# Will this change to a Trainium2 kernel pass its check?

The kernel runs 3 model parts in a row (vitl, musicgen, llama1b) on the 8 cores of one Trainium2 chip. It is written with Tile and Bass and kept as a source tree under src/, which a build step joins into one file. The check builds it, runs it in the instruction-level simulator with the race detector on, and compares the outputs with a reference. The source before the change passes.

## The change

~~~diff
--- a/src/common/arena.py
+++ b/src/common/arena.py
@@ -31,7 +31,7 @@
 _work, _top = _ends(_w, WORK)
 PLAN |= _work
 PLAN["vitl_entry"] = PLAN["llama_down"]
-PLAN["vitl_rows"] = (PLAN["vitl_wq"][0], PLAN["vitl_wo"][1])
+PLAN["vitl_rows"] = (PLAN["llama_down"][0] + 6 * KB, PLAN["llama_down"][0] + 14 * KB)
 PLAN["mg_rows"] = (PLAN["mg_wq"][0], PLAN["mg_wo"][1])
 PLAN["llama_hid"] = (PLAN["vitl_up"][0], PLAN["vitl_down"][1])
 assert BASE + _top <= END, BASE + _top - END
--- a/src/common/consts.py
+++ b/src/common/consts.py
@@ -20,10 +20,11 @@
     nc = k.nc
     g, v = nc.gpsimd, nc.vector
     with k.section("consts") as s:
+        s.dve(v.memset(c.zero[:], 0.0))
+        s.ends(s.dve, c.zero)
         s.pool(g.memset(c.ident[:], 1.0))
         s.pool(g.memset(c.mask[:], 0.0))
         s.pool(g.memset(c.power[:], -0.5))
-        s.dve(v.memset(c.zero[:], 0.0))
         s.pool(g.memset(c.ones[:], 1.0))
         s.pool(g.memset(c.dummy[:], 0.0))
         n = s.pool(g.memset(c.odd[:], 0.0))
@@ -44,7 +45,7 @@
             n = s.dve(v.tensor_copy(out=c.odd[:, t, 48 * t : 48 * t + 48], in_=c.ident[0:TILE, 1:TILE:2]))
         v.wait_ge(s.dve.sem, n)
         s.dve(v.tensor_scalar(out=c.odd8[:], in0=c.odd[:], scalar1=0.125, scalar2=None, op0=A.mult))
-        s.rest(*c.all())
+        s.rest(*(t for t in c.all() if t is not c.zero))
 def preload(k, func):
     with k.section("table") as s:
         s.act(k.nc.scalar.activation(out=k.consts.dummy[:, 1:2], in_=k.consts.dummy[:, 0:1], func=func))
--- a/src/common/fold.py
+++ b/src/common/fold.py
@@ -19,8 +19,8 @@
             if more is None:
                 s.dve(nc.vector.tensor_copy(out=out[:], in_=src))
             else:
-                s.dve(nc.vector.tensor_tensor(out=out[:], in0=src, in1=vec[more], op=A.add))
-                s.rest(vec.wide)
+                s.dve(nc.vector.tensor_tensor(out=out[:], in0=src, in1=more, op=A.add))
+                s.rest(*k.tensors_of(more))
             s.ends(s.dve, out)
         s.rest(bank)
 def scale(k, name, weights, vec, gain):
--- a/src/common/vectors.py
+++ b/src/common/vectors.py
@@ -22,6 +22,30 @@
         return self.raw[:, self.at[name]]
 def over_channels(src):
     return src.rearrange("(p j) -> p j", j=8)
-def one_each(src):
-    return src.rearrange("(p o) -> p o", o=1)
+class Columns:
+    def __init__(self, k, layer, spec):
+        self.k, self.layer, self.spec = k, layer, spec
+        width = sum(src.shape[1] for _, src in spec)
+        self.row = k.arena.place("vitl_entry", f"{layer}_row", [1, width], BF16)
+        self.wide = k.arena.place("const", f"{layer}_columns", [128, width // 128], F32)
+        self.at, n = {}, 0
+        for name, src in spec:
+            self.at[name] = slice(n, n + src.shape[1])
+            n += src.shape[1]
+    def load(self, engine):
+        for name, src in self.spec:
+            engine.dma_start(out=self.row[:, self.at[name]], in_=src)
+    def spread(self, bank):
+        k, nc = self.k, self.k.nc
+        n = self.wide.shape[1]
+        with k.section(f"{self.layer}_columns") as s:
+            for i in range(n):
+                ins = nc.tensor.matmul(k.banks[bank][:, i : i + 1], lhsT=self.row[:, 128 * i : 128 * i + 128], rhs=k.consts.ones[:, 0:1], start=True, stop=True)
+            p = s.pe(ins)
+            nc.vector.wait_ge(s.pe.sem, p)
+            s.dve(nc.vector.tensor_copy(out=self.wide[:], in_=k.banks[bank][:, 0:n]))
+            s.rest(self.row, self.wide, k.consts.ones, k.banks[bank])
+    def __getitem__(self, name):
+        at = self.at[name]
+        return self.wide[:, at.start // 128 : at.stop // 128]
 
--- a/src/schedule.py
+++ b/src/schedule.py
@@ -48,9 +48,9 @@
     fold.products(k, "vitl_fold", [vitl_mlp.products(v)], 3)
     v.vec.widen()
     fold.biases(k, "vitl_fold_out", [vitl_mlp.products(v)], 3)
+    vitl_mlp.prepare(k, v)
     vitl_own.after_attention(k, v, 0)
     x.normed(first)
-    vitl_mlp.prepare(k, v)
     fold.products(k, "mg_fold", mg_prepare.products(m), 2)
     m.vec.widen()
     fold.biases(k, "mg_fold_out", mg_prepare.products(m), 2)
@@ -83,7 +83,7 @@
     mg_prepare.source(k, m)
     mg_prepare.later(k, m)
     mg_attn.rows(k, m, 1)
-    k.stream.pump(llama[6:9], "llama_load6", behind=[first.norm])
+    k.stream.pump(llama[6:8], "llama_load6", behind=[first.norm])
     mg_cross.rows(k, m, 0)
     mg_attn.mix(k, m, 1)
     x.scatter_half(second)
@@ -95,8 +95,8 @@
     mg_own.after_cross(k, m, 0)
     x.normed(first)
     mg_cross.rows(k, m, 1)
-    k.stream.pump(llama[9:12], "llama_load9", behind=[first.norm])
     store(k, outs[0], 1, second.rows)
+    k.stream.pump(llama[8:12], "llama_load8", behind=[first.norm])
     mg_mlp.up(k, m, 0)
     mg_cross.mix(k, m, 1)
     x.scatter_half(second)
@@ -128,8 +128,9 @@
     for q in (0, 1):
         k.nc.sync.dma_start(out=outs[2][:, 1024 * q : 1024 * q + 1024], in_=l.all[:, q, :])
 def enter(k, v, m, l, llama):
+    vitl_enter.load(k, v)
     v.first.load(k.nc.scalar)
-    vitl_enter.load(k, v)
+    v.cols.load(k.nc.scalar)
     consts.build(k)
     k.stream.pump(v.loads(), "vitl_load")
     v.vec.load(k.nc.scalar)
@@ -141,6 +142,7 @@
     l.vec.load(k.nc.gpsimd)
     v.first.widen()
     vitl_enter.flip(k, v)
+    v.cols.spread(7)
     vitl_enter.heads(k, v, 0)
     vitl_enter.heads(k, v, 1)
 
--- a/src/vitl/attn.py
+++ b/src/vitl/attn.py
@@ -8,6 +8,6 @@
 def mix(k, p, h):
     w = k.half[h]
     with k.section(f"vitl_mix{h}") as s:
-        mix_half(k, s, w, lambda t: [(k.half[c // 2].v[:, c % 2, :], 96) for c in range(4)], p.wo, p.first["bv"])
-        s.rest(*w.probs, *k.flipT, *(k.half[i].v for i in (0, 1)), w.mixT, p.wo, p.first.wide, k.consts.ident, *k.banks.half(h))
+        mix_half(k, s, w, lambda t: [(k.half[c // 2].v[:, c % 2, :], 96) for c in range(4)], p.wo, p.cols["bv"])
+        s.rest(*w.probs, *k.flipT, *(k.half[i].v for i in (0, 1)), w.mixT, p.wo, p.cols.wide, k.consts.ident, *k.banks.half(h))
 
--- a/src/vitl/enter.py
+++ b/src/vitl/enter.py
@@ -4,7 +4,7 @@
 from src.common.warm import warm
 from src.common.project import q_and_k, values
 from src.vitl.config import EPS
-WARM = (10, 4, 4)
+WARM = (9, 3, 3)
 DVE_TILES = 5
 def load(k, p):
     for c in range(3):
@@ -52,7 +52,7 @@
     w = k.half[h]
     with k.section(f"vitl_heads{h}") as s:
         hT = lambda j: p.hT[:, j, 192 * h : 192 * h + 192]
-        q_and_k(k, s, w, hT, p.wq, p.wk, p.first["bq"], p.first["bk"])
+        q_and_k(k, s, w, hT, p.wq, p.wk, p.cols["bq"], p.cols["bk"])
         values(k, s, w, hT, p.wv)
-        s.rest(w.qT, w.kT, w.v, p.hT, p.wq, p.wk, p.wv, p.first.wide, k.banks.of(h, 0, 1), k.banks.of(h, 1, 1))
+        s.rest(w.qT, w.kT, w.v, p.hT, p.wq, p.wk, p.wv, p.cols.wide, k.banks.of(h, 0, 1), k.banks.of(h, 1, 1))
 
--- a/src/vitl/mlp.py
+++ b/src/vitl/mlp.py
@@ -5,7 +5,7 @@
 from src.vitl.config import GATE
 WARM = (8, 0)
 def products(p):
-    return [p.up], p.vec, "b_m", p.bup, "bup"
+    return [p.up], p.vec, "b_m", p.bup, p.cols["bup"]
 def prepare(k, p):
     with k.section("vitl_gate_bias") as s:
         s.dve(k.nc.vector.tensor_scalar(out=p.bgate[:], in0=p.bup[:], scalar1=GATE, scalar2=None, op0=A.mult))
--- a/src/vitl/plan.py
+++ b/src/vitl/plan.py
@@ -1,6 +1,6 @@
 from src.common.norm import Moments
 from src.common.ops import BF16, F32, OWN
-from src.common.vectors import Vectors, one_each, over_channels
+from src.common.vectors import Columns, Vectors, over_channels
 class Plan:
     def __init__(self, k):
         a, ins = k.arena, k.ins
@@ -17,9 +17,10 @@
         self.bo, self.bdown = entry("vitl_bo", [1, 1024]), entry("vitl_bdown", [1, 1024])
         self.gate = [a.place("flipT", f"vitl_gate{t}", [128, 192], F32, at=1536 * t) for t in (0, 1)]
         self.moments = [Moments(k, "vitl_entry", f"mx{c}") for c in range(3)]
-        c, e = over_channels, one_each
-        self.first = Vectors(k, "vitl", [("g_a", c(i["g_a"][:])), ("b_a", c(i["b_a"][:])), ("bq", e(i["b_q"][:])), ("bk", e(i["b_k"][:])), ("bv", e(i["b_v"][:]))])
-        self.vec = Vectors(k, "vitl_m", [("g_m", c(i["g_m"][:])), ("b_m", c(i["b_m"][:])), ("bup", i["b_up"][:].rearrange("(m p) -> p m", p=128))])
+        c = over_channels
+        self.first = Vectors(k, "vitl", [("g_a", c(i["g_a"][:])), ("b_a", c(i["b_a"][:]))])
+        self.vec = Vectors(k, "vitl_m", [("g_m", c(i["g_m"][:])), ("b_m", c(i["b_m"][:]))])
+        self.cols = Columns(k, "vitl", [(n, i[b][:].unsqueeze(0)) for n, b in (("bq", "b_q"), ("bk", "b_k"), ("bv", "b_v"), ("bup", "b_up"))])
         self.bup = a.place("const", "vitl_up_bias", [128, 4], F32)
         self.bgate = a.place("const", "vitl_gate_bias", [128, 4], F32)
     def loads(self):
~~~

## Review

The change moves vitl_rows inside llama_down, adds a Columns tile in vitl_entry, and reorders loads. What does src/common/arena.py say of the placement of regions and of PLAN entries?

~~~text
$ cat -n src/common/arena.py | sed -n '1,80p'
1	from src.common.ops import BF16, F32
2	SIZE = {BF16: 2, F32: 4}
3	BASE, END = 16512, 229344
4	KB = 1024
5	WEIGHTS = {
6	    "vitl_wq": 2 * KB, "vitl_wk": 2 * KB, "vitl_wv": 2 * KB, "vitl_wo": 2 * KB,
7	    "vitl_up": 8 * KB, "vitl_down": 8 * KB,
8	    "mg_wq": 2 * KB, "mg_wk": 2 * KB, "mg_wv": 2 * KB, "mg_wo": 2 * KB,
9	    "mg_cq": 2 * KB, "mg_ck": 1536, "mg_cv": 1536, "mg_co": 2 * KB,
10	    "mg_up": 8 * KB, "mg_down": 8 * KB,
11	    "llama_gate": 32 * KB, "llama_up": 32 * KB, "llama_down": 32 * KB,
12	}
13	WORK = {
14	    "norm": 4 * 2 * KB,
15	    "hT": 2 * 3 * KB,
16	    "send": 4 * 2 * KB,
17	    "recv": 4 * 2 * KB,
18	    "probs": 4 * 1536,
19	    "flipT": 2 * 1536,
20	    "heads": 3840,
21	    "own": 4 * 2 * KB,
22	    "const": 4 * KB,
23	}
24	def _ends(start, sizes):
25	    out = {}
26	    for name, size in sizes.items():
27	        out[name] = (start, start + size)
28	        start += size
29	    return out, start
30	PLAN, _w = _ends(0, WEIGHTS)
31	_work, _top = _ends(_w, WORK)
32	PLAN |= _work
33	PLAN["vitl_entry"] = PLAN["llama_down"]
34	PLAN["vitl_rows"] = (PLAN["vitl_wq"][0], PLAN["vitl_wo"][1])
35	PLAN["mg_rows"] = (PLAN["mg_wq"][0], PLAN["mg_wo"][1])
36	PLAN["llama_hid"] = (PLAN["vitl_up"][0], PLAN["vitl_down"][1])
37	assert BASE + _top <= END, BASE + _top - END
38	class Arena:
39	    def __init__(self, nc):
40	        self.nc, self.used = nc, {}
41	    def place(self, region, name, shape, dtype, at=None):
42	        lo, hi = PLAN[region]
43	        size = SIZE[dtype]
44	        for n in shape[1:]:
45	            size *= n
46	        if at is None:
47	            at = self.used.get(region, 0)
48	            self.used[region] = at + (size + 31) // 32 * 32
49	        assert lo + at + size <= hi, (region, name, at, size, hi - lo)
50	        return self.nc.alloc_sbuf_tensor_at(name, list(shape), dtype, offset=BASE + lo + at)
~~~

The arena lines show place() advances a per-region offset rounded to 32 bytes, with llama_down 32 KB long. Which lines in src place tiles, and in which regions, so that the residents of vitl_entry and vitl_rows are known?

~~~text
$ grep -rnE 'place\(|Moments\(|Vectors\(|vitl_rows|vitl_entry' src
src/vitl/attn.py:5:    with k.section(f"vitl_rows{h}") as s:
src/vitl/plan.py:8:        self.wq, self.wk, self.wv = (a.place(f"vitl_{n}", f"vitl_{n}", [128, 8, 128], BF16) for n in ("wq", "wk", "wv"))
src/vitl/plan.py:9:        self.wo = a.place("vitl_wo", "vitl_wo", [128, 1024], BF16)
src/vitl/plan.py:10:        self.up = a.place("vitl_up", "vitl_up", [128, 8, 512], BF16)
src/vitl/plan.py:11:        self.down = a.place("vitl_down", "vitl_down", [128, 4, 1024], BF16)
src/vitl/plan.py:12:        entry = lambda name, shape, dtype=BF16: a.place("vitl_entry", name, shape, dtype)
src/vitl/plan.py:18:        self.gate = [a.place("flipT", f"vitl_gate{t}", [128, 192], F32, at=1536 * t) for t in (0, 1)]
src/vitl/plan.py:19:        self.moments = [Moments(k, "vitl_entry", f"mx{c}") for c in range(3)]
src/vitl/plan.py:21:        self.first = Vectors(k, "vitl", [("g_a", c(i["g_a"][:])), ("b_a", c(i["b_a"][:])), ("bq", e(i["b_q"][:])), ("bk", e(i["b_k"][:])), ("bv", e(i["b_v"][:]))])
src/vitl/plan.py:22:        self.vec = Vectors(k, "vitl_m", [("g_m", c(i["g_m"][:])), ("b_m", c(i["b_m"][:])), ("bup", i["b_up"][:].rearrange("(m p) -> p m", p=128))])
src/vitl/plan.py:23:        self.bup = a.place("const", "vitl_up_bias", [128, 4], F32)
src/vitl/plan.py:24:        self.bgate = a.place("const", "vitl_gate_bias", [128, 4], F32)
src/musicgen/plan.py:7:        self.wq, self.wk, self.wv, self.cq = (a.place(f"mg_{n}", f"mg_{n}", [128, 8, 128], BF16) for n in ("wq", "wk", "wv", "cq"))
src/musicgen/plan.py:8:        self.ck, self.cv = (a.place(f"mg_{n}", f"mg_{n}", [128, 6, 128], BF16) for n in ("ck", "cv"))
src/musicgen/plan.py:9:        self.wo, self.co = (a.place(f"mg_{n}", f"mg_{n}", [128, 1024], BF16) for n in ("wo", "co"))
src/musicgen/plan.py:10:        self.up = a.place("mg_up", "mg_up", [128, 8, 512], BF16)
src/musicgen/plan.py:11:        self.down = a.place("mg_down", "mg_down", [128, 4, 1024], BF16)
src/musicgen/plan.py:12:        self.mem = a.place("vitl_entry", "mem", [128, 768], BF16)
src/musicgen/plan.py:13:        self.memT = a.place("vitl_entry", "memT", [128, 6, 128], BF16)
src/musicgen/plan.py:14:        self.kT = a.place("heads", "mem_kT", [128, 128], BF16)
src/musicgen/plan.py:15:        self.v = a.place("heads", "mem_v", [128, 128], BF16)
src/musicgen/plan.py:16:        self.bias = a.place("const", "mg_bias", [128, 3], F32)
src/musicgen/plan.py:17:        self.cbias = a.place("const", "mg_cbias", [128, 1], F32)
src/musicgen/plan.py:18:        self.ubias = a.place("const", "mg_ubias", [128, 4], F32)
src/musicgen/plan.py:19:        self.zero = a.place("const", "mg_zero", [128, 1], F32)
src/musicgen/plan.py:21:        self.vec = Vectors(k, "mg", [(n, over_channels(self.ins[n][:])) for n in names])
src/schedule.py:34:    k.flipT = [k.arena.place("flipT", f"flipT{t}", [128, 768], BF16) for t in (0, 1)]
src/common/norm.py:4:        self.raw = k.arena.place(region, f"{name}_raw", [128, 2, 6], F32)
src/common/norm.py:5:        self.mv = k.arena.place(region, f"{name}_mv", [128, 2], F32)
src/common/norm.py:6:        self.rs = k.arena.place(region, f"{name}_rs", [128, 2], F32)
src/common/arena.py:33:PLAN["vitl_entry"] = PLAN["llama_down"]
src/common/arena.py:34:PLAN["vitl_rows"] = (PLAN["vitl_wq"][0], PLAN["vitl_wo"][1])
src/common/arena.py:41:    def place(self, region, name, shape, dtype, at=None):
src/common/work.py:6:        tiles = lambda region, name: [place(region, f"{name}{2 * h + t}", [TILE, 1024], BF16, at=(2 * h + t) * 2048) for t in (0, 1)]
src/common/work.py:8:        self.rows = place("vitl_rows", f"vitl_rows{h}", [TILE, 2, 1024], BF16)
src/common/work.py:9:        self.rows1 = place("mg_rows", f"mg_rows{h}", [TILE, 2, 1024], BF16)
src/common/work.py:10:        self.norm = place("norm", f"norm{h}", [TILE, 2, 1024], BF16)
src/common/work.py:11:        self.hT = place("hT", f"hT{h}", [128, 8, HALF], BF16)
src/common/work.py:12:        self.qT = place("heads", f"qT{h}", [128, HALF], BF16)
src/common/work.py:13:        self.kT = place("heads", f"kT{h}", [128, HALF], BF16)
(73 lines in all)
~~~

How does src/schedule.py order the folds and the first llama chunks?

~~~text
$ cat -n src/schedule.py | sed -n '1,80p'
1	import concourse.bass as bass
2	from concourse import mybir
3	from src.common import consts, fold
4	from src.common.core import Core
5	from src.common.exchange import Exchange
6	from src.common.ops import BF16, F
7	from src.common.stream import Stream
8	from src.common.work import Half
9	from src.llama1b import down as llama_down
10	from src.llama1b import gate as llama_gate
11	from src.llama1b import rows as llama_rows
12	from src.llama1b.plan import Plan as LlamaPlan
13	from src.musicgen import attn as mg_attn
14	from src.musicgen import cross as mg_cross
15	from src.musicgen import mlp as mg_mlp
16	from src.musicgen import own as mg_own
17	from src.musicgen import prepare as mg_prepare
18	from src.musicgen.plan import Plan as MgPlan
19	from src.vitl import attn as vitl_attn
20	from src.vitl import enter as vitl_enter
21	from src.vitl import mlp as vitl_mlp
22	from src.vitl import own as vitl_own
23	from src.vitl.plan import Plan as VitlPlan
24	E = mybir.EngineType
25	def store(k, out, h, rows):
26	    for t in (0, 1):
27	        at = 96 * (2 * h + t)
28	        k.nc.sync.dma_start(out=out[at : at + 96, :], in_=rows[:, t, :])
29	def run(tc, ins, outs):
30	    k = Core(tc, ins, outs)
31	    k.ds = bass.ds
32	    k.stream = Stream(k)
33	    k.half = [Half(k, h) for h in (0, 1)]
34	    k.flipT = [k.arena.place("flipT", f"flipT{t}", [128, 768], BF16) for t in (0, 1)]
35	    v, m, l = VitlPlan(k), MgPlan(k), LlamaPlan(k)
36	    k.x = Exchange(k, [t for w in k.half for t in (*w.recv, w.norm, w.rows, w.rows1)])
37	    with tc.manual_schedule(engines={E.Activation, E.DVE, E.Pool, E.SP}):
38	        stages(k, v, m, l, outs)
39	    k.x.close()
40	def stages(k, v, m, l, outs):
41	    first, second = k.half
42	    x, llama = k.x, l.loads()
43	    enter(k, v, m, l, llama)
44	    vitl_attn.rows(k, v, 0)
45	    vitl_attn.mix(k, v, 0)
46	    x.scatter_half(first)
47	    vitl_attn.rows(k, v, 1)
48	    fold.products(k, "vitl_fold", [vitl_mlp.products(v)], 3)
49	    v.vec.widen()
50	    fold.biases(k, "vitl_fold_out", [vitl_mlp.products(v)], 3)
51	    vitl_own.after_attention(k, v, 0)
52	    x.normed(first)
53	    vitl_mlp.prepare(k, v)
54	    fold.products(k, "mg_fold", mg_prepare.products(m), 2)
55	    m.vec.widen()
56	    fold.biases(k, "mg_fold_out", mg_prepare.products(m), 2)
57	    vitl_attn.mix(k, v, 1)
58	    x.scatter_half(second)
59	    consts.preload(k, F.Sigmoid)
60	    k.stream.pump(llama[0:3], "llama_load0", behind=[first.norm])
61	    vitl_mlp.up(k, v, 0)
62	    vitl_own.after_attention(k, v, 1)
63	    x.normed(second)
64	    vitl_mlp.down(k, v, 0)
65	    x.scatter_half(first)
66	    vitl_own.result(k, v, 0)
67	    x.normed(first)
68	    x.result(first, first.rows, 6)
69	    mg_prepare.heads(k, m)
70	    vitl_mlp.up(k, v, 1)
71	    consts.preload(k, F.Exp)
72	    k.stream.pump(llama[3:6], "llama_load3", behind=[first.norm])
73	    mg_attn.rows(k, m, 0)
74	    vitl_mlp.down(k, v, 1)
75	    x.scatter_half(second)
76	    mg_attn.mix(k, m, 0)
77	    x.scatter_half(first)
78	    vitl_own.result(k, v, 1)
79	    x.normed(second)
80	    x.result(second, second.rows, 6)
~~~

The placement grep named vitl_entry users (vitl moments, mem, memT) and src/common/work.py for vitl_rows; schedule lines 40-80 place vitl_mlp.prepare and the first llama pumps. What follows in stages and enter around the moved pumps?

~~~text
$ cat -n src/schedule.py | sed -n '80,150p'
80	    x.result(second, second.rows, 6)
81	    mg_own.after_attention(k, m, 0)
82	    x.normed(first)
83	    mg_prepare.source(k, m)
84	    mg_prepare.later(k, m)
85	    mg_attn.rows(k, m, 1)
86	    k.stream.pump(llama[6:9], "llama_load6", behind=[first.norm])
87	    mg_cross.rows(k, m, 0)
88	    mg_attn.mix(k, m, 1)
89	    x.scatter_half(second)
90	    mg_cross.mix(k, m, 0)
91	    x.scatter_half(first)
92	    mg_own.after_attention(k, m, 1)
93	    x.normed(second)
94	    store(k, outs[0], 0, first.rows)
95	    mg_own.after_cross(k, m, 0)
96	    x.normed(first)
97	    mg_cross.rows(k, m, 1)
98	    k.stream.pump(llama[9:12], "llama_load9", behind=[first.norm])
99	    store(k, outs[0], 1, second.rows)
100	    mg_mlp.up(k, m, 0)
101	    mg_cross.mix(k, m, 1)
102	    x.scatter_half(second)
103	    mg_mlp.down(k, m, 0)
104	    x.scatter_half(first)
105	    mg_own.after_cross(k, m, 1)
106	    x.normed(second)
107	    l.vec.widen()
108	    mg_own.result(k, m, 0)
109	    x.result(first, first.rows1, 4)
110	    mg_mlp.up(k, m, 1)
111	    consts.preload(k, F.Silu)
112	    llama_rows.flip(k, l)
113	    mg_mlp.down(k, m, 1)
114	    x.scatter_half(second)
115	    llama_rows.pick(k, l)
116	    store(k, outs[1], 0, first.rows1)
117	    llama_rows.scale(k, l)
118	    llama_gate.gate(k, l)
119	    mg_own.result(k, m, 1)
120	    x.result(second, second.rows1, 4)
121	    store(k, outs[1], 1, second.rows1)
122	    for q in (0, 1):
123	        llama_down.down(k, l, q)
124	        x.scatter(q, l.send[q], l.recv[q])
125	    for q in (0, 1):
126	        llama_down.own(k, l, q)
127	        x.gather(6 + q, l.y[q][:], l.all[:, q, :])
128	    for q in (0, 1):
129	        k.nc.sync.dma_start(out=outs[2][:, 1024 * q : 1024 * q + 1024], in_=l.all[:, q, :])
130	def enter(k, v, m, l, llama):
131	    v.first.load(k.nc.scalar)
132	    vitl_enter.load(k, v)
133	    consts.build(k)
134	    k.stream.pump(v.loads(), "vitl_load")
135	    v.vec.load(k.nc.scalar)
136	    k.stream.pump(m.loads(), "mg_load")
137	    consts.preload(k, F.Exp)
138	    vitl_enter.norm(k, v)
139	    vitl_enter.load_own(k, v)
140	    m.vec.load(k.nc.gpsimd)
141	    l.vec.load(k.nc.gpsimd)
142	    v.first.widen()
143	    vitl_enter.flip(k, v)
144	    vitl_enter.heads(k, v, 0)
145	    vitl_enter.heads(k, v, 1)
~~~

Which tiles does src/vitl/plan.py put in vitl_entry, and with which shapes and sizes?

~~~text
$ cat -n src/vitl/plan.py | sed -n '1,40p'
1	from src.common.norm import Moments
2	from src.common.ops import BF16, F32, OWN
3	from src.common.vectors import Vectors, one_each, over_channels
4	class Plan:
5	    def __init__(self, k):
6	        a, ins = k.arena, k.ins
7	        i = self.ins = {n.removeprefix("vitl_"): ins[n] for n in ins if n.startswith("vitl_")}
8	        self.wq, self.wk, self.wv = (a.place(f"vitl_{n}", f"vitl_{n}", [128, 8, 128], BF16) for n in ("wq", "wk", "wv"))
9	        self.wo = a.place("vitl_wo", "vitl_wo", [128, 1024], BF16)
10	        self.up = a.place("vitl_up", "vitl_up", [128, 8, 512], BF16)
11	        self.down = a.place("vitl_down", "vitl_down", [128, 4, 1024], BF16)
12	        entry = lambda name, shape, dtype=BF16: a.place("vitl_entry", name, shape, dtype)
13	        self.x = [entry(f"x{c}", [128, 1024]) for c in range(3)]
14	        self.n = [entry(f"xn{c}", [128, 1024]) for c in range(3)]
15	        self.hT = entry("xT", [128, 8, 384])
16	        self.xown = [entry(f"xown{h}", [OWN, 1024]) for h in (0, 1)]
17	        self.bo, self.bdown = entry("vitl_bo", [1, 1024]), entry("vitl_bdown", [1, 1024])
18	        self.gate = [a.place("flipT", f"vitl_gate{t}", [128, 192], F32, at=1536 * t) for t in (0, 1)]
19	        self.moments = [Moments(k, "vitl_entry", f"mx{c}") for c in range(3)]
20	        c, e = over_channels, one_each
21	        self.first = Vectors(k, "vitl", [("g_a", c(i["g_a"][:])), ("b_a", c(i["b_a"][:])), ("bq", e(i["b_q"][:])), ("bk", e(i["b_k"][:])), ("bv", e(i["b_v"][:]))])
22	        self.vec = Vectors(k, "vitl_m", [("g_m", c(i["g_m"][:])), ("b_m", c(i["b_m"][:])), ("bup", i["b_up"][:].rearrange("(m p) -> p m", p=128))])
23	        self.bup = a.place("const", "vitl_up_bias", [128, 4], F32)
24	        self.bgate = a.place("const", "vitl_gate_bias", [128, 4], F32)
25	    def loads(self):
26	        i = self.ins
27	        t = lambda n: i[n][:, :].rearrange("(p j) e -> p j e", j=8)
28	        return [(self.wk, t("w_k")), (self.wq, t("w_q")), (self.wv, t("w_v")), (self.wo, i["w_o"][:, :]), (self.up, t("w_up")),
29	                (self.bo, i["b_o"][:].unsqueeze(0)), (self.down, i["w_down"][:, :].rearrange("(m p) e -> p m e", p=128)),
30	                (self.bdown, i["b_down"][:].unsqueeze(0))]
~~~

In vitl_entry, x 6 KB, xn 6 KB, xT 6 KB come first, so vitl_rows at 6-14 KB falls on xn and xT. Hazards: that overlap, bank 7, shifted semaphore sets, zero's early end, fold's bup. How does src/common/core.py define section, rest, ends and tensors_of, which the change to constants and fold relies on?

~~~text
$ cat -n src/common/core.py | sed -n '1,80p'
1	from concourse import mybir
2	from src.common.arena import Arena
3	from src.common.banks import Banks
4	ENGINES = ("pe", "act", "dve", "pool", "sp")
5	SETS = 8
6	class Count:
7	    def __init__(self, sem):
8	        self.sem, self.n = sem, 0
9	    def __call__(self, ins, by=1):
10	        ins.then_inc(self.sem, by)
11	        self.n += by
12	        return self.n
13	class Section:
14	    def __init__(self, core, name):
15	        self.core, self.name, self.done, self.others = core, name, {}, []
16	        turn = core.turn % SETS
17	        core.turn += 1
18	        self.pe, self.act, self.dve, self.pool, self.sp = (Count(s) for s in core.sets[turn])
19	    def __enter__(self):
20	        self.guard = self.core.tc.tile_critical(name=self.name, done=self.done)
21	        self.guard.__enter__()
22	        return self
23	    def ends(self, count, *tensors):
24	        self.done.setdefault((count.sem, count.n), []).extend(t[:] for t in tensors)
25	    def rest(self, *tensors):
26	        self.others += [t[:] for t in tensors]
27	    def __exit__(self, *exc):
28	        for count in (self.pe, self.act, self.dve, self.pool, self.sp):
29	            if count.n:
30	                self.done.setdefault((count.sem, count.n), []).extend(self.others)
31	        return self.guard.__exit__(*exc)
32	class Core:
33	    def __init__(self, tc, ins, outs):
34	        self.tc, self.nc, self.ins, self.outs = tc, tc.nc, ins, outs
35	        self.arena, self.banks = Arena(tc.nc), Banks(tc.nc)
36	        self.sets = [[tc.alloc_semaphore(f"s{i}_{e}") for e in ENGINES] for i in range(SETS)]
37	        self.turn = 0
38	    def section(self, name):
39	        return Section(self, name)
40	    def tensors_of(self, *views, but=()):
41	        found = {v.tensor.name: v.tensor for v in (x[:] for x in views)}
42	        for t in but:
43	            found.pop(t[:].tensor.name, None)
44	        return list(found.values())
~~~

When can a remote core write vitl_rows through src/common/exchange.py, now that it lies on xn and xT?

~~~text
$ cat -n src/common/exchange.py | sed -n '1,80p'
1	GROUP = [list(range(8))]
2	SLOTS = 8
3	class Exchange:
4	    def __init__(self, core, outs):
5	        self.core = core
6	        self.guard = core.tc.collective(replica_groups=GROUP, sems=SLOTS, shared_outs=[o[:] for o in outs])
7	        self.cc = self.guard.__enter__()
8	    def close(self):
9	        self.guard.__exit__(None, None, None)
10	    def _arrives(self, slot, inc, out):
11	        self.cc.wait_inc(self.cc.sems[slot], inc, acquire=[out[:]])
12	    def scatter(self, slot, part, out, rows=12):
13	        inc = self.cc.remote_dma_broadcast_einops(
14	            out[:], part[:], remote_sem=self.cc.sems[slot], rearrange="R (S i) f -> S (R i) f", sizes={"i": rows})
15	        self._arrives(slot, inc, out)
16	    def gather(self, slot, rows, out):
17	        inc = self.cc.remote_dma_broadcast_einops(
18	            out, rows, remote_sem=self.cc.sems[slot], repeat="R i f -> S (R i) f")
19	        self._arrives(slot, inc, out)
20	    def scatter_half(self, w):
21	        for t in (0, 1):
22	            self.scatter(2 * w.h + t, w.send[t], w.recv[t])
23	    def gather_half(self, slot, w, rows, out):
24	        inc = self.cc.remote_dma_broadcast_einops(
25	            out[:], rows[:], remote_sem=self.cc.sems[slot + w.h], repeat="R (t i) f -> S (R i) t f", sizes={"t": 2})
26	        self._arrives(slot + w.h, inc, out)
27	    def normed(self, w):
28	        self.gather_half(4, w, w.yn, w.norm)
29	    def result(self, w, out, slot):
30	        self.gather_half(slot, w, w.top, out)
~~~

What is the order of llama loads in src/llama1b/plan.py, and which entries of the list are the down pieces?

~~~text
$ cat -n src/llama1b/plan.py | sed -n '1,40p'
1	from src.common.ops import BF16, F32
2	from src.common.vectors import Vectors, over_channels
3	from src.llama1b.config import ROWS
4	class Plan:
5	    def __init__(self, k):
6	        a, ins = k.arena, k.ins
7	        self.ins = {n.removeprefix("llama1b_"): ins[n] for n in ins if n.startswith("llama1b_")}
8	        pieces = lambda n, shape: [a.place(f"llama_{n}", f"llama_{n}{i}", shape, BF16, at=8192 * i) for i in range(4)]
9	        self.gate, self.up, self.down = pieces("gate", [128, 4, 1024]), pieces("up", [128, 4, 1024]), pieces("down", [128, 2, 2048])
10	        hid = lambda name, shape, dtype=BF16: a.place("llama_hid", f"l_{name}", shape, dtype)
11	        self.hT = hid("hT", [128, 16, ROWS])
12	        self.hid = hid("hid", [ROWS, 1024])
13	        self.hidT = hid("hidT", [128, 8, ROWS])
14	        self.act = hid("act", [ROWS, 1024], F32)
15	        self.picked = hid("picked", [ROWS, 1024])
16	        self.y = [a.place("probs", f"l_y{q}", [12, 1024], BF16, at=0) if q == 0 else hid("y1", [12, 1024]) for q in (0, 1)]
17	        self.scale = a.place("const", "l_scale", [ROWS, 4], F32)
18	        w = k.half[0]
19	        self.rows, self.send, self.recv, self.all = w.rows1, w.send, w.recv, w.norm
20	        g = self.ins["g_m"]
21	        self.vec = Vectors(k, "llama", [("g0", over_channels(g[0:1024])), ("g1", over_channels(g[1024:2048]))])
22	    def wide(self, name):
23	        w = self.ins[name]
24	        for half in (0, 1):
25	            rows = w[1024 * half : 1024 * half + 1024, :].rearrange("(p j) e -> p j e", j=8)
26	            for q in (0, 4):
27	                yield rows[:, q : q + 4, :]
28	    def loads(self):
29	        rows = self.ins["w_down"][:, :].rearrange("(m p) e -> p m e", p=128)
30	        both = [x for pair in zip(zip(self.gate, self.wide("w_gate")), zip(self.up, self.wide("w_up"))) for x in pair]
31	        return both + [(t, rows[:, 2 * i : 2 * i + 2, :]) for i, t in enumerate(self.down)]
~~~

Llama loads are gate and up interleaved, entries 8 to 11 being down; vitl_rows and llama_down pieces 0 and 1 overlap. Reuse of semaphores stays open. Which lines in docs speak of done and tile_critical?

~~~text
$ grep -rnE 'tile_critical|done=' docs
(library or docs, not printed)
~~~

The docs grep pointed to docs/trainium-docs/programming-models/02-tile.md lines 118-160. What do they require of done values and shared memory?

~~~text
$ cat -n docs/trainium-docs/programming-models/02-tile.md | sed -n '133,166p'
(library or docs, not printed)
~~~

For sections with done=, 02-tile.md says that tensors placed by alloc_sbuf_tensor_at on shared bytes under different names count as aliases, whose accesses Tile orders in ordinary code and between a body and the code around it, but not against each other within one body, and that an increment of a listed semaphore waits until the previous section's count on it is complete. In src/common, where is mix_half defined and how does it use the bias slice passed as a p.cols entry?

~~~text
$ grep -rnE 'bias|bq|bk|bv|zero|def ' src/common
src/common/flip.py:4:def flip_half(k, s, w, warmers=0):
src/common/flip.py:8:        s.rest(k.consts.zero)
src/common/mix.py:3:def mix_half(k, s, w, values, wo, bias):
src/common/mix.py:18:        mixed[t] = s.dve(nc.vector.tensor_scalar(out=w.mixT[:, tile(t)], in0=bank[:, 0:TILE], scalar1=bias, scalar2=None, op0=A.add))
src/common/mix.py:22:def flip_rows(k, s, w, t, vs):
src/common/mix.py:35:def send_tile(k, s, w, t, pairs):
src/common/norm.py:3:    def __init__(self, k, region, name):
src/common/norm.py:7:    def all(self):
src/common/norm.py:9:def scales(k, s, m, rows, eps):
src/common/owner.py:4:def sum_rows(k, s, w, residual):
src/common/owner.py:16:def top_part(k, s, w, banks, done):
src/common/owner.py:23:def own_norm(k, s, w, banks, eps, low):
src/common/owner.py:34:        s.act(nc.scalar.activation(out=w.yn[:, LEFT], in_=banks[0], func=F.Identity, bias=m.rs[0:OWN, 1:2], scale=m.rs[0:OWN, 0:1]))
src/common/owner.py:41:    a = s.act(nc.scalar.activation(out=w.yn[:, RIGHT], in_=banks[1], func=F.Identity, bias=m.rs[0:OWN, 1:2], scale=m.rs[0:OWN, 0:1]))
src/common/owner.py:47:def own(k, name, w, residual, eps=None, low=False):
src/common/warm.py:1:def warm(k, bank, n):
src/common/warm.py:2:    zero = k.consts.zero
src/common/warm.py:4:        k.nc.tensor.matmul(bank[:, 0:512], lhsT=zero[:, 0:128], rhs=zero[:], start=True, stop=True)
src/common/arena.py:24:def _ends(start, sizes):
src/common/arena.py:39:    def __init__(self, nc):
src/common/arena.py:41:    def place(self, region, name, shape, dtype, at=None):
src/common/work.py:4:    def __init__(self, k, h):
src/common/work.py:23:    def softmax_rows(self):
src/common/core.py:7:    def __init__(self, sem):
src/common/core.py:9:    def __call__(self, ins, by=1):
src/common/core.py:14:    def __init__(self, core, name):
src/common/core.py:19:    def __enter__(self):
src/common/core.py:23:    def ends(self, count, *tensors):
src/common/core.py:25:    def rest(self, *tensors):
src/common/core.py:27:    def __exit__(self, *exc):
src/common/core.py:33:    def __init__(self, tc, ins, outs):
src/common/core.py:38:    def section(self, name):
src/common/core.py:40:    def tensors_of(self, *views, but=()):
src/common/banks.py:3:    def __init__(self, nc):
src/common/banks.py:5:    def of(self, half, tile, i):
src/common/banks.py:7:    def half(self, half):
src/common/banks.py:9:    def __getitem__(self, i):
src/common/banks.py:11:def b16(bank):
src/common/stream.py:4:    def __init__(self, core):
src/common/stream.py:7:    def pump(self, loads, name, depth=RING, behind=()):
(82 lines in all)
~~~

How does src/common/mix.py order its reads of v and of both halves before the send, which is the step that peers need before they write vitl_rows here?

~~~text
$ cat -n src/common/mix.py | sed -n '1,60p'
1	from src.common.banks import b16
2	from src.common.ops import A, F, LEFT, RIGHT, TILE, tile
3	def mix_half(k, s, w, values, wo, bias):
4	    nc, b = k.nc, w
5	    flipped, mixed = {}, {}
6	    for t in (0, 1):
7	        flipped[t] = flip_rows(k, s, w, t, values(t))
8	    for t in (0, 1):
9	        (nc.tensor).wait_ge(*flipped[t])
10	        bank, vs = k.banks.of(w.h, t, 1), values(t)
11	        for head in (0, 1):
12	            r = slice(64 * head, 64 * head + 64)
13	            for i, (v, n) in enumerate(vs):
14	                col = (head * len(vs) + i) * TILE
15	                ins = nc.tensor.matmul(bank[r, 0:TILE], lhsT=v[0:n, r], rhs=k.flipT[t][0:n, col : col + TILE], start=i == 0, stop=i == len(vs) - 1)
16	        m = s.pe(ins)
17	        nc.vector.wait_ge(s.pe.sem, m)
18	        mixed[t] = s.dve(nc.vector.tensor_scalar(out=w.mixT[:, tile(t)], in0=bank[:, 0:TILE], scalar1=bias, scalar2=None, op0=A.add))
19	    for t in (0, 1):
20	        nc.tensor.wait_ge(s.dve.sem, mixed[t])
21	        send_tile(k, s, w, t, [(w.mixT[:, tile(t)], wo[:])])
22	def flip_rows(k, s, w, t, vs):
23	    nc, b = k.nc, w
24	    bank, n = b16(k.banks.of(w.h, t, 0)), vs[0][1]
25	    for head in (0, 1):
26	        for i in range(len(vs)):
27	            col = (head * len(vs) + i) * TILE
28	            ins = nc.tensor.transpose(bank[0:n, col : col + TILE], b.probs[t][:, head, n * i : n * i + n], k.consts.ident[0:TILE, 0:TILE])
29	    p, cols = s.pe(ins), 2 * len(vs) * TILE
30	    if t == 0:
31	        nc.scalar.wait_ge(s.pe.sem, p)
32	        return s.act.sem, s.act(nc.scalar.activation(out=k.flipT[t][0:n, 0:cols], in_=bank[0:n, 0:cols], func=F.Copy))
33	    nc.vector.wait_ge(s.pe.sem, p)
34	    return s.dve.sem, s.dve(nc.vector.tensor_copy(out=k.flipT[t][0:n, 0:cols], in_=bank[0:n, 0:cols]))
35	def send_tile(k, s, w, t, pairs):
36	    nc = k.nc
37	    left, right = k.banks.of(w.h, t, 0), k.banks.of(w.h, t, 1)
38	    for bank, cols in ((left, LEFT), (right, RIGHT)):
39	        for i, (lhsT, rhs) in enumerate(pairs):
40	            ins = nc.tensor.matmul(bank[0:TILE, :], lhsT=lhsT, rhs=rhs[:, cols], start=i == 0, stop=i == len(pairs) - 1)
41	        n = s.pe(ins)
42	    nc.scalar.wait_ge(s.pe.sem, n - 1)
43	    s.act(nc.scalar.activation(out=w.send[t][:, LEFT], in_=left[0:TILE, :], func=F.Copy))
44	    nc.vector.wait_ge(s.pe.sem, n)
45	    s.dve(nc.vector.tensor_copy(out=w.send[t][:, RIGHT], in_=right[0:TILE, :]))
46	    s.ends(s.act, w.send[t])
47	    s.ends(s.dve, w.send[t])
~~~

mix_half reads v of both halves on PE before its send, so a peer's result write into vitl_rows follows the xT reads. What shared_outs demands of bytes that a local load overwrites later stays open with low weight. Other hazards followed on the read lines come out ordered. Does the check of the changed kernel agree that it passes?

## Verdict

1. The change puts vitl_rows on bytes 6-14 KB of llama_down: xn and the first 2 KB of xT. Peers send result rows after mlp.down, which follows the exchanged mix; mix_half reads v of both halves on PE, behind flip and heads. For the second half, mix 1 also follows the heads 1 projections.
2. Down pieces 0 and 1 share those bytes. plan.py lines 29-31 make entries 8-11 the down pieces. They now load after both store calls on SP, and Tile orders accesses to tensors hand-placed on shared bytes under different names by alloc_sbuf_tensor_at, in ordinary code and between a body and the code around it (02-tile.md line 154). The stores need results of lines 68 and 80, so no cycle is seen.
3. The new row (1792 bytes) precedes mem and memT in vitl_entry: 26 KB + 384 + 1792 + 3072 = 31872 of 32768 bytes. It fits.
4. Bank 7 in spread is listed in rest. DVE waits for the last PE matmul. Seven columns match 896 values; bup column m keeps its 128 values.
5. zero is the first DVE increment, so value 1 is true.
6. prepare reads bup after fold.biases.
7. Open: treatment of later local writes over shared_outs bytes; likely ordered by the acquire and the store.

Forecast: passes.

## The check

~~~text
tile_stack_vitl_musicgen_llama1b.py: 38 modules, 1167 lines
Relative error of output 0 in the simulator: 3.859e-03
Relative error of output 1 in the simulator: 5.946e-03
Relative error of output 2 in the simulator: 6.979e-03
1 passed
~~~

## What the pass rests on

The check passed, with relative errors from 3.859e-03 to 6.979e-03, so the verdict agrees with it. The overlap of vitl_rows0 (6-10 KB) with down piece 0 (0-8 KB) leans on the place of the down loads. Does moving entry 8 back ahead of the store of first.rows break the check?

The load of llama_down0, entry 8 of the list, stands after both stores of the vitl result in src/schedule.py. It guards bytes 6-8 KB of the llama_down region, which vitl_rows0 shares with that piece, until outs[0] is stored. With entry 8 back in the pump of llama_load6, the load comes after the arrival of x.result for first.rows and before its store, in traced order. The two tensors have different names and the store stands outside the pump's body, so Tile should order the accesses as aliases: likely no race arises, but the store reads llama_down0's bytes.

~~~diff
--- a/src/schedule.py
+++ b/src/schedule.py
@@ -83,7 +83,7 @@
     mg_prepare.source(k, m)
     mg_prepare.later(k, m)
     mg_attn.rows(k, m, 1)
-    k.stream.pump(llama[6:8], "llama_load6", behind=[first.norm])
+    k.stream.pump(llama[6:9], "llama_load6", behind=[first.norm])
     mg_cross.rows(k, m, 0)
     mg_attn.mix(k, m, 1)
     x.scatter_half(second)
@@ -96,7 +96,7 @@
     x.normed(first)
     mg_cross.rows(k, m, 1)
     store(k, outs[0], 1, second.rows)
-    k.stream.pump(llama[8:12], "llama_load8", behind=[first.norm])
+    k.stream.pump(llama[9:12], "llama_load8", behind=[first.norm])
     mg_mlp.up(k, m, 0)
     mg_cross.mix(k, m, 1)
     x.scatter_half(second)
~~~

Bad read: the simulator should stop at the store of vitl_rows0 to outs[0] with a message that its bytes are potentially conflicting with llama_down0; the build likely succeeds and no race should be named.

~~~text
tile_stack_vitl_musicgen_llama1b.py: 38 modules, 1167 lines
E   concourse.bass_interp.WorkerFailure: Worker process crashed during simulation: 2 (exit code 1), 3 (exit code 1), 4 (exit code 1), 5 (exit code 1), 6 (exit code 1), 7 (exit code 1), 8 (exit code 1)
E   Worker 2 raised RuntimeError: Attempt to read data for sbuf tensor timed_kernel/vitl_rows0_98 (id: 10) accessed memory that's potentially conflicting with
E     - timed_kernel/llama_down0_214 (debug: Some(OpDebugInfo(OpDebugInfoData { op_name: None, tensorizer_id: None, filename: Some("tile_stack_vitl_musicgen_llama1b.py"), lineno: Some(69), bass_funcname: Some("common_arena__Arena.place"), kernel_name: Some("test_tile_stack_vitl_musicgen_llama1b:timed_kernel"), 
E    [len(self.mem_ids) = 149]
E   caused by RuntimeError: in instruction I-2029: OpDebugInfo(OpDebugInfoData { op_name: None, tensorizer_id: None, filename: Some("tile_stack_vitl_musicgen_llama1b.py"), lineno: Some(1031), bass_funcname: Some("schedule__store"), kernel_name: Some("test_tile_stack_vitl_musicgen_llama1b:timed_kernel"), 
E   (The other workers' errors are in this exception's `raised`, and on stderr.)
1 failed
~~~

## Why

In src/common/arena.py the change moves vitl_rows to bytes 6-14 KB of llama_down, so vitl_rows0 (6-10 KB) shares 6-8 KB with llama_down0 (0-8 KB). In src/schedule.py the changed kernel pumps llama[8:12], the four down pieces, after both stores to outs[0], and it passed. With entry 8 alone moved back into llama_load6, after x.result for first.rows and ahead of its store, the check failed: worker 2 stopped in schedule__store, since the vitl_rows0 bytes it read potentially conflicted with llama_down0. The runs do not isolate the other down pieces, bank 7, the new row in vitl_entry or the early end of zero.

In these runs, the kernels that passed had no load onto the bytes of vitl_rows0 written between x.result for first.rows and its store; the one that failed had one.

Read before the verdict: src/common/arena.py:1-80, src/schedule.py:1-80, src/schedule.py:80-150, src/vitl/plan.py:1-40, src/common/core.py:1-80, src/common/exchange.py:1-80, src/llama1b/plan.py:1-40, docs/trainium-docs/programming-models/02-tile.md:133-166, src/common/mix.py:1-60.
